# Will this change to a Trainium2 kernel pass its check?

The kernel runs 3 model parts in a row (fastc, vitl, phimoe) on the 8 cores of one Trainium2 chip. It is written with Tile and Bass and kept as a source tree under src/, which a build step joins into one file. The check builds it, runs it in the instruction-level simulator with the race detector on, and compares the outputs with a reference. The source before the change passes.

## The change

~~~diff
--- a/src/common/norms.py
+++ b/src/common/norms.py
@@ -42,44 +42,46 @@
     return list(range(tiles)) if alone else [k for j in range(half) for k in (half + j, j)]
 class Turner:
     def __init__(self, m, done, home, rows, p=None):
-        self.m, self.done, self.home, self.rows, self.p, self.free = m, done, home, rows, p or slice(0, 128), [None, None]
+        self.m, self.done, self.home, self.rows, self.p, self.free = m, done, home, rows, p or slice(0, 128), {}
         self.pitch = self.p.stop - self.p.start
-    def flip(self, src, tiles, xn=None):
+    def flip(self, src, tiles, xn=None, first=6):
         m, half, ticks = self.m, tiles // 2, []
         for i in range(2):
-            m.pe.wait(xn, self.free[i])
+            m.pe.wait(xn, self.free.get(first + i))
             for j in range(half):
-                to = m.arena.bank16(6 + i)[:, j * self.pitch : (j + 1) * self.pitch]
+                to = m.arena.bank16(first + i)[:, j * self.pitch : (j + 1) * self.pitch]
                 t = m.nc.tensor.transpose(to, src(i * half + j), m.const.ident[self.p, self.p])
             ticks.append(m.pe.did(t))
-        self.flipped = ticks
-        return ticks
-    def _bank(self, i, half):
-        return self.m.arena.bank16(6 + i)[:, 0 : half * self.pitch].rearrange("p (k t) -> p k t", t=self.pitch)
-    def plain(self, out, tiles, cols=None):
-        m, half, ticks, cols = self.m, tiles // 2, [], cols or slice(0, self.rows)
+        self.flipped = first, ticks
+        self.done.at(ticks[1], m.arena.pairs[first // 2])
+        return self.flipped
+    def _bank(self, b, half):
+        return self.m.arena.bank16(b)[:, 0 : half * self.pitch].rearrange("p (k t) -> p k t", t=self.pitch)
+    def _read(self, b, tick):
+        self.free[b] = tick
+        self.done.at(tick, self.m.arena.pairs[b // 2], self.home)
+    def plain(self, out, tiles, of=None):
+        m, half, ticks, (first, flipped) = self.m, tiles // 2, [], of or self.flipped
         for i, line in enumerate((m.act, m.dve)):
-            line.wait(self.flipped[i])
-            src, dst = self._bank(i, half)[:, :, cols], out[:, i * half : (i + 1) * half, :]
-            self.free[i] = line.did(m.nc.scalar.copy(out=dst, in_=src) if i == 0 else m.nc.vector.tensor_copy(out=dst, in_=src))
-            ticks += [self.free[i]] * half
-            self.done.at(self.free[i], m.arena.pairs[3], self.home)
+            line.wait(flipped[i])
+            src, dst = self._bank(first + i, half)[:, :, 0 : self.rows], out[:, i * half : (i + 1) * half, :]
+            t = line.did(m.nc.scalar.copy(out=dst, in_=src) if i == 0 else m.nc.vector.tensor_copy(out=dst, in_=src))
+            self._read(first + i, t)
+            ticks += [t] * half
         return ticks
     def scaled(self, out, tiles, gain, bias, func=ACT.Identity, alone=False):
-        m, half, ticks = self.m, tiles // 2, []
+        m, half, ticks, (first, flipped) = self.m, tiles // 2, [], self.flipped
         for i in range(2):
             by_act = i == 0 or alone or func != ACT.Identity
             line = m.act if by_act else m.dve
-            line.wait(self.flipped[i])
+            line.wait(flipped[i])
             for j in range(half):
-                k, src = i * half + j, self._bank(i, half)[:, j, 0 : self.rows]
+                k, src = i * half + j, self._bank(first + i, half)[:, j, 0 : self.rows]
                 if by_act:
                     t = m.nc.scalar.activation(out=out[:, k, :], in_=src, func=func, scale=gain(k), bias=bias(k))
                 else:
                     t = m.nc.vector.tensor_scalar(out[:, k, :], src, gain(k), bias(k), ALU.mult, ALU.add)
                 ticks.append(line.did(t))
-            self.free[i] = ticks[-1]
-            self.done.at(ticks[-1], m.arena.pairs[3], self.home)
-        self.done.at(self.flipped[1], m.arena.pairs[3])
+            self._read(first + i, ticks[-1])
         return ticks
 
--- a/src/fastc/attend.py
+++ b/src/fastc/attend.py
@@ -36,7 +36,7 @@
         m.pe.wait(rest, zero)
         a = Attention(m, 0.125, *items(m, f), f.rinv, m.const.tops)
         a.play(ORDER)
-        stay_warm(m, 8, a.pair_free[0])
+        stay_warm(m, 12, a.pair_free[0])
         m.act.did(nc.scalar.activation(out=f.rinv[:, 3:4], in_=m.const.half[0:ROWS, 0:1], func=m.fn.Silu))
         done.pe = [f.qT, f.kT, f.rest, f.V, m.const.tops, m.const.minus, m.const.ident, m.const.pick, *f.PT, *m.arena.pairs]
         done.act = [f.qT, f.rinv, m.const.half, *f.PT, *m.arena.pairs[2:]]
--- a/src/fastc/conv.py
+++ b/src/fastc/conv.py
@@ -4,21 +4,20 @@
 from src.common.norms import Turner, in_turn
 from src.common.warm import keep_warm, stay_warm
 from src.fastc.config import EPS, GROUPS, HALO, ROWS, TAPS, WINDOW
-def project(m, f, done, key, w, hT, order):
+def project(m, f, done, key, w, hT, order, bank):
     nc, pe, dve, made = m.nc, m.pe, m.dve, []
     for g in range(GROUPS):
-        add_row(m, m.arena.bank(4 + g)[0:ROWS, :], *f.row(key), ROWS)
+        add_row(m, m.arena.bank(bank + g)[0:ROWS, :], *f.row(key), ROWS)
     for g in range(GROUPS):
-        ps, ticks = m.arena.bank(4 + g)[0:ROWS, :], hT(g)
+        ps, ticks = m.arena.bank(bank + g)[0:ROWS, :], hT(g)
         for n, k in enumerate(order):
             pe.wait(ticks[k])
             last = nc.tensor.matmul(ps, lhsT=f.hT[:, g, k, :], rhs=w[:, k, :], start=False, stop=n == 3)
         made.append(pe.did(last))
     def add(g):
         dve.wait(made[g])
-        t = dve.did(nc.vector.tensor_tensor(f.x[:, g, :], m.arena.bank(4 + g)[0:ROWS, :], f.x[:, g, :], ALU.add))
-        if key == "b_pw2":
-            done.at(t, m.arena.pairs[2])
+        t = dve.did(nc.vector.tensor_tensor(f.x[:, g, :], m.arena.bank(bank + g)[0:ROWS, :], f.x[:, g, :], ALU.add))
+        done.at(t, m.arena.pairs[bank // 2])
         return f.x[:, g, :], t
     out = f.norm.norm_both(m, [lambda: add(0), lambda: add(1)], EPS)
     for g in range(GROUPS if key == "b_pw2" else 0):
@@ -55,16 +54,20 @@
         turner = Turner(m, done, f.hT, ROWS)
         for c in (slice(0, HALO), slice(HALO + WINDOW, 224)):
             zero = pool.did(nc.gpsimd.memset(f.u[:, :, c], 0.0))
+        mix_block = lambda g: lambda k: f.mix_got[:, g, 128 * k : 128 * k + 128]
+        mixT = {}
         def turned_mix(g):
-            turner.flip(lambda k: f.mix_got[:, g, 128 * k : 128 * k + 128], 4)
-            return turner.plain(f.hT[:, g, :, :], 4)
-        xn = project(m, f, done, "b_o", f.wo, turned_mix, in_turn(4))
+            if g == 0:
+                of = [turner.flip(mix_block(j), 4, first=first) for j, first in enumerate((6, 0))]
+                mixT.update((j, turner.plain(f.hT[:, j, :, :], 4, of[j])) for j in range(GROUPS))
+            return mixT[g]
+        xn = project(m, f, done, "b_o", f.wo, turned_mix, in_turn(4), 4)
         done.at(pe.now(), f.wo)
-        keep_warm(m, 7)
+        keep_warm(m, 6)
         hT = []
         for g in range(GROUPS):
             turner.flip(xn_block(g), 4, xn[g])
-            keep_warm(m, 3 if g else 6)
+            keep_warm(m, 2 if g else 6)
             hT.append(turner.scaled(f.hT[:, g, :, :], 4, lambda k: f.cols("g_c", k), lambda k: f.cols("b_c", k), alone=g == 0))
         made = gates = gated(m, f, hT)
         done.at(act.now(), f.gate, m.arena.pairs[0])
@@ -79,20 +82,18 @@
                     last = nc.tensor.matmul(ps, lhsT=f.u[:, t, c : c + 128], rhs=f.diag[:, t, j, :], start=j == 0, stop=j == TAPS - 1)
             conved.append((m.arena.bank(4 + g)[0:ROWS, :], pe.did(last)))
         xn = s.norm_both(m, [lambda: conved[0], lambda: conved[1]], EPS)
-        keep_warm(m, 4)
         def turned_dw(g):
             turner.flip(xn_block(g), 4, xn[g])
             keep_warm(m, 2, 3)
             return turner.scaled(f.hT[:, g, :, :], 4, lambda k: f.cols("g_dw", k), lambda k: f.cols("b_dw", k), ACT.Silu)
         done.at(pe.now(), f.u)
         done.at(gates, f.gate, f.u, m.arena.pairs[1])
-        pe.wait(xn[1])
-        project(m, f, done, "b_pw2", f.pw2, turned_dw, range(4))
+        project(m, f, done, "b_pw2", f.pw2, turned_dw, range(4), 0)
         done.at(pe.now(), f.hT)
-        stay_warm(m, 7)
+        stay_warm(m, 4)
         done.pe = [f.mix_got, m.const.ident, m.const.pick, f.rows, f.pw1, f.diag, f.pw2, *m.arena.pairs[0:3]]
         done.act = [f.late.cols]
-        done.dve = [f.x, *s.own(), f.late.cols, f.mask]
+        done.dve = [f.x, *s.own(), f.late.cols, f.mask, m.arena.pairs[2]]
         done.pool = [s.rstd, s.mv, m.const.half]
         done.at(zero, f.u)
 
~~~

## Review

The diff moves conv.py's project from fixed banks 4 and 5 to a bank argument and has Turner.flip use banks 0 and 1 for one mix block. This look reads src/fastc/conv.py around its hunks: which banks do gated, the convolution and project use, and which waits and done entries stand around them?

~~~text
$ cat -n src/fastc/conv.py | sed -n '1,80p'
1	from src.common.consts import add_row
2	from src.common.engines import Banks, section
3	from src.common.names import ACT, ALU
4	from src.common.norms import Turner, in_turn
5	from src.common.warm import keep_warm, stay_warm
6	from src.fastc.config import EPS, GROUPS, HALO, ROWS, TAPS, WINDOW
7	def project(m, f, done, key, w, hT, order):
8	    nc, pe, dve, made = m.nc, m.pe, m.dve, []
9	    for g in range(GROUPS):
10	        add_row(m, m.arena.bank(4 + g)[0:ROWS, :], *f.row(key), ROWS)
11	    for g in range(GROUPS):
12	        ps, ticks = m.arena.bank(4 + g)[0:ROWS, :], hT(g)
13	        for n, k in enumerate(order):
14	            pe.wait(ticks[k])
15	            last = nc.tensor.matmul(ps, lhsT=f.hT[:, g, k, :], rhs=w[:, k, :], start=False, stop=n == 3)
16	        made.append(pe.did(last))
17	    def add(g):
18	        dve.wait(made[g])
19	        t = dve.did(nc.vector.tensor_tensor(f.x[:, g, :], m.arena.bank(4 + g)[0:ROWS, :], f.x[:, g, :], ALU.add))
20	        if key == "b_pw2":
21	            done.at(t, m.arena.pairs[2])
22	        return f.x[:, g, :], t
23	    out = f.norm.norm_both(m, [lambda: add(0), lambda: add(1)], EPS)
24	    for g in range(GROUPS if key == "b_pw2" else 0):
25	        done.at(out[g], f.norm.xn[g])
26	    return out
27	def gated(m, f, hT):
28	    nc, pe, act, dve = m.nc, m.pe, m.act, m.dve
29	    gates, values, (rows, at) = Banks(m, (0, 1)), Banks(m, (2, 3)), f.row("b_pw1")
30	    for t in range(4):
31	        b = [gates.take(), values.take()]
32	        ps = [m.arena.bank(i)[:, 0:WINDOW] for i in b]
33	        nc.tensor.matmul(ps[1], lhsT=rows[:, t * 128 : t * 128 + 128], rhs=m.const.pick[:, at, 0:WINDOW], start=True, stop=False)
34	        for j, c in ((0, 512 + t * 128), (1, t * 128)):
35	            out = ps[j].rearrange("p (g t) -> p g t", g=GROUPS)
36	            for n, k in enumerate(in_turn(4)):
37	                pe.wait(hT[0][k], hT[1][k])
38	                last = nc.tensor.matmul(out, lhsT=f.pw1[:, k, c : c + 128], rhs=f.hT[:, :, k, :], start=j == 0 and n == 0, stop=n == 3)
39	            ready = pe.did(last)
40	            if j == 0:
41	                act.wait(ready)
42	                gate = act.did(nc.scalar.activation(out=f.gate[:, t, :], in_=ps[0], func=ACT.Tanh, scale=0.5, bias=f.gate_bias(t)))
43	                gates.give(b[0], gate)
44	        dve.wait(ready, gate)
45	        made = dve.did(nc.vector.scalar_tensor_tensor(f.u[:, t, HALO : HALO + WINDOW], f.gate[:, t, :], 1.0, ps[1], ALU.add, ALU.mult))
46	        values.give(b[1], made)
47	    dve.wait(made)
48	    for side, c in ((0, HALO), (1, WINDOW)):
49	        made = dve.did(nc.vector.tensor_scalar(f.u[:, :, c : c + HALO], f.u[:, :, c : c + HALO], f.mask[:, side : side + 1], None, ALU.mult))
50	    return made
51	def conv(m, f):
52	    nc, pe, act, dve, pool, s = m.nc, m.pe, m.act, m.dve, m.pool, f.norm
53	    xn_block = lambda g: lambda k: s.xn[g][:, 128 * k : 128 * k + 128]
54	    with section(m, "conv") as done:
55	        turner = Turner(m, done, f.hT, ROWS)
56	        for c in (slice(0, HALO), slice(HALO + WINDOW, 224)):
57	            zero = pool.did(nc.gpsimd.memset(f.u[:, :, c], 0.0))
58	        def turned_mix(g):
59	            turner.flip(lambda k: f.mix_got[:, g, 128 * k : 128 * k + 128], 4)
60	            return turner.plain(f.hT[:, g, :, :], 4)
61	        xn = project(m, f, done, "b_o", f.wo, turned_mix, in_turn(4))
62	        done.at(pe.now(), f.wo)
63	        keep_warm(m, 7)
64	        hT = []
65	        for g in range(GROUPS):
66	            turner.flip(xn_block(g), 4, xn[g])
67	            keep_warm(m, 3 if g else 6)
68	            hT.append(turner.scaled(f.hT[:, g, :, :], 4, lambda k: f.cols("g_c", k), lambda k: f.cols("b_c", k), alone=g == 0))
69	        made = gates = gated(m, f, hT)
70	        done.at(act.now(), f.gate, m.arena.pairs[0])
71	        keep_warm(m, 2, 5)
72	        pe.wait(made, zero)
73	        conved = []
74	        for g in range(GROUPS):
75	            for t in range(4):
76	                ps = m.arena.bank(4 + g)[:, t * 128 : t * 128 + 128]
77	                for j in range(TAPS):
78	                    c = g * ROWS + j
79	                    last = nc.tensor.matmul(ps, lhsT=f.u[:, t, c : c + 128], rhs=f.diag[:, t, j, :], start=j == 0, stop=j == TAPS - 1)
80	            conved.append((m.arena.bank(4 + g)[0:ROWS, :], pe.did(last)))
~~~

conv.py lines 29 to 43 put the gates in banks 0 and 1 and the values in 2 and 3; project held 4 and 5, and keep_warm stands between these uses. Hazards to weigh: warm-up writes into banks 0, 1, 6 or 7 while unread, b_pw2 adding in banks 0 and 1, the dropped pe.wait(xn[1]), pair 2's release. Which lines define and call the warm-up helpers named in the diff?

~~~text
$ grep -rnE 'keep_warm|stay_warm' src
src/vitl/project.py:5:from src.common.warm import keep_warm
src/vitl/project.py:38:        keep_warm(m, 9)
src/vitl/enter.py:4:from src.common.warm import keep_warm
src/vitl/enter.py:36:        keep_warm(m, 8)
src/common/warm.py:4:def stay_warm(m, n, free=None):
src/common/warm.py:6:    keep_warm(m, n - 1)
src/common/warm.py:8:def keep_warm(m, n, bank=0):
src/phimoe/prepare.py:3:from src.common.warm import idle_matmul, keep_warm
src/phimoe/prepare.py:41:        keep_warm(m, 4)
src/fastc/start.py:4:from src.common.warm import keep_warm
src/fastc/start.py:61:        keep_warm(m, 6)
src/fastc/start.py:67:        keep_warm(m, 2)
src/fastc/final.py:4:from src.common.warm import keep_warm
src/fastc/final.py:20:        keep_warm(m, 9 if g else 1)
src/fastc/conv.py:5:from src.common.warm import keep_warm, stay_warm
src/fastc/conv.py:63:        keep_warm(m, 7)
src/fastc/conv.py:67:            keep_warm(m, 3 if g else 6)
src/fastc/conv.py:71:        keep_warm(m, 2, 5)
src/fastc/conv.py:82:        keep_warm(m, 4)
src/fastc/conv.py:85:            keep_warm(m, 2, 3)
src/fastc/conv.py:92:        stay_warm(m, 7)
src/fastc/ffn.py:5:from src.common.warm import keep_warm
src/fastc/ffn.py:31:            keep_warm(m, 3 if g else warm, 3)
src/fastc/attend.py:4:from src.common.warm import keep_warm, stay_warm
src/fastc/attend.py:35:        keep_warm(m, 13)
src/fastc/attend.py:39:        stay_warm(m, 8, a.pair_free[0])
src/fastc/qkv.py:6:from src.common.warm import keep_warm
src/fastc/qkv.py:40:            keep_warm(m, 0 if g else 5, 3)
src/fastc/qkv.py:47:            keep_warm(m, 0 if g else 2, 4)
~~~

The grep answered where the helpers live: src/common/warm.py line 4 defines stay_warm and line 8 keep_warm with a default bank of 0. stay_warm follows b_pw2, which now sums in banks 0 and 1. Which bank, start flag and wait do the warm-up matmuls carry?

~~~text
$ cat -n src/common/warm.py | sed -n '1,40p'
1	def idle_matmul(m, out):
2	    pick = m.const.pick[:, :, :].rearrange("p j c -> p (j c)")
3	    return m.nc.tensor.matmul(out, lhsT=m.const.ident[:, :], rhs=pick[:, 0:512], start=True, stop=True)
4	def stay_warm(m, n, free=None):
5	    m.pe.wait(free)
6	    keep_warm(m, n - 1)
7	    m.pe.did(idle_matmul(m, m.arena.bank(0)))
8	def keep_warm(m, n, bank=0):
9	    for _ in range(n):
10	        idle_matmul(m, m.arena.bank(bank))
~~~

warm.py lines 1 to 10 show stay_warm(m, 4) with no free tick waits for nothing given and writes 512 columns of bank 0 with start=True; b_pw2's group 0 sum now sits in bank 0 until DVE's add(0). Where are wait, did, done.at and section defined?

~~~text
$ grep -rnE 'def (wait|did|at|now|section|give|take|bank|bank16|norm_both|add_row|own)\b|class (Banks|Line|Arena|Done|Engine|Section)|pairs *=|self\.pairs' src
src/common/arena.py:4:class Arena:
src/common/arena.py:9:        self.pairs = [nc.alloc_psum_tensor(f"banks{2 * i}{2 * i + 1}", [128, 2, BANK], F32) for i in range(4)]
src/common/arena.py:10:    def at(self, name, shape, dtype):
src/common/arena.py:22:    def bank(self, i):
src/common/arena.py:23:        return self.pairs[i // 2][:, i % 2, :]
src/common/arena.py:24:    def bank16(self, i):
src/common/engines.py:2:class Line:
src/common/engines.py:5:    def did(self, ins):
src/common/engines.py:9:    def wait(self, *ticks):
src/common/engines.py:17:    def now(self):
src/common/engines.py:19:class Done:
src/common/engines.py:22:    def at(self, tick, *tensors):
src/common/engines.py:26:def section(m, name):
src/common/engines.py:42:class Banks:
src/common/engines.py:45:    def take(self):
src/common/engines.py:50:    def give(self, b, tick):
src/common/consts.py:25:def add_row(m, out, rows, j, n, first=True, last=False):
src/common/norms.py:30:    def norm_both(self, m, made, eps):
src/common/norms.py:38:    def own(self):
~~~

The grep shows banks come from four raw PSUM tensors in arena.py line 9, and the ticks and sections lie in engines.py lines 2 to 50. Is a tick just a semaphore count, and does a section order its own engines beyond explicit waits?

~~~text
$ cat -n src/common/engines.py | sed -n '1,55p'
1	from contextlib import contextmanager
2	class Line:
3	    def __init__(self, sem, engine):
4	        self.engine, self.sem, self.n, self.seen = engine, sem, 0, {}
5	    def did(self, ins):
6	        ins.then_inc(self.sem, 1)
7	        self.n += 1
8	        return self, self.n
9	    def wait(self, *ticks):
10	        for tick in ticks:
11	            if tick is None:
12	                continue
13	            line, n = tick
14	            if self.seen.get(line, 0) < n:
15	                self.engine.wait_ge(line.sem, n)
16	                self.seen[line] = n
17	    def now(self):
18	        return self, self.n
19	class Done:
20	    def __init__(self):
21	        self.pe, self.act, self.dve, self.pool, self.more = [], [], [], [], {}
22	    def at(self, tick, *tensors):
23	        line, n = tick
24	        self.more.setdefault((line.sem, n), []).extend(tensors)
25	@contextmanager
26	def section(m, name):
27	    lines = {"pe": m.pe, "act": m.act, "dve": m.dve, "pool": m.pool}
28	    for line in lines.values():
29	        line.n, line.seen = 0, {}
30	    done, table = Done(), {}
31	    with m.tc.tile_critical(name=name, done=table):
32	        yield done
33	        for key, line in lines.items():
34	            tensors = getattr(done, key)
35	            assert line.n > 0 or not tensors, (name, key)
36	            if line.n:
37	                table.setdefault((line.sem, line.n), []).extend(whole(t) for t in tensors)
38	        for key, tensors in done.more.items():
39	            table.setdefault(key, []).extend(whole(t) for t in tensors)
40	def whole(t):
41	    return t[(slice(None),) * len(t.shape)]
42	class Banks:
43	    def __init__(self, m, banks):
44	        self.m, self.banks, self.turn, self.free = m, banks, 0, {}
45	    def take(self):
46	        b = self.banks[self.turn % len(self.banks)]
47	        self.turn += 1
48	        self.m.pe.wait(self.free.get(b))
49	        return b
50	    def give(self, b, tick):
51	        self.free[b] = tick
~~~

norms.py line 30 holds norm_both, which consumes add(0) and add(1) in project. Does norm_both make PE wait for DVE's reads of banks 0 and 1, and in which order does it call the two adds?

~~~text
$ cat -n src/common/norms.py | sed -n '1,80p'
1	from src.common.names import ACT, ALU, BF16, F32
2	class Norm:
3	    def __init__(self, m, name, rows, groups, width, first=0):
4	        self.rows, self.groups, self.width, self.p = rows, groups, width, slice(first, first + rows)
5	        self.parts = max(1, width // 512)
6	        at = m.arena.at
7	        self.stats = at(name + "_stats", [128, groups, self.parts, 6], F32)
8	        self.mv = at(name + "_mv", [128, groups, 2], F32)
9	        self.rstd = at(name + "_rstd", [128, groups], F32)
10	        self.xn = [at(f"{name}_xn{g}", [128, width], BF16) for g in range(groups)]
11	    def clear(self, m):
12	        return m.pool.did(m.nc.gpsimd.memset(self.mv[:, :, :], 1.0))
13	    def part(self, m, g, c, x, ready):
14	        m.dve.wait(ready)
15	        self.last = m.dve.did(m.nc.vector.bn_stats(out=self.stats[self.p, g, c, :], in_=x))
16	    def measure(self, m, g, eps):
17	        nc, dve, pool, p = m.nc, m.dve, m.pool, self.p
18	        dve.wait(self.last)
19	        dve.wait(dve.did(nc.vector.bn_aggr(out=self.mv[p, g, :], in_=self.stats[p, g, :, :])))
20	        pool.wait(dve.did(nc.vector.tensor_scalar(self.mv[p, g, 1:2], self.mv[p, g, 1:2], eps, None, ALU.add)))
21	        return pool.did(nc.gpsimd.tensor_tensor(self.rstd[:, g : g + 1], self.mv[:, g, 1:2], m.const.half[:, 0:1], ALU.pow))
22	    def rows_of(self, g):
23	        return self.mv[self.p, g, 0:1], self.rstd[self.p, g : g + 1]
24	    def apply(self, m, g, x, eps, root=None):
25	        m.dve.wait(root or self.measure(m, g, eps))
26	        return m.dve.did(m.nc.vector.tensor_scalar(self.xn[g][self.p, :], x, *self.rows_of(g), ALU.subtract, ALU.mult))
27	    def norm(self, m, g, x, eps, ready):
28	        self.part(m, g, 0, x, ready)
29	        return self.apply(m, g, x, eps)
30	    def norm_both(self, m, made, eps):
31	        x0, t = made[0]()
32	        self.part(m, 0, 0, x0, t)
33	        root = self.measure(m, 0, eps)
34	        x1, t1 = made[1]()
35	        first = self.apply(m, 0, x0, eps, root)
36	        self.part(m, 1, 0, x1, t1)
37	        return [first, self.apply(m, 1, x1, eps)]
38	    def own(self):
39	        return [self.stats, self.mv, self.rstd]
40	def in_turn(tiles, alone=False):
41	    half = tiles // 2
42	    return list(range(tiles)) if alone else [k for j in range(half) for k in (half + j, j)]
43	class Turner:
44	    def __init__(self, m, done, home, rows, p=None):
45	        self.m, self.done, self.home, self.rows, self.p, self.free = m, done, home, rows, p or slice(0, 128), [None, None]
46	        self.pitch = self.p.stop - self.p.start
47	    def flip(self, src, tiles, xn=None):
48	        m, half, ticks = self.m, tiles // 2, []
49	        for i in range(2):
50	            m.pe.wait(xn, self.free[i])
51	            for j in range(half):
52	                to = m.arena.bank16(6 + i)[:, j * self.pitch : (j + 1) * self.pitch]
53	                t = m.nc.tensor.transpose(to, src(i * half + j), m.const.ident[self.p, self.p])
54	            ticks.append(m.pe.did(t))
55	        self.flipped = ticks
56	        return ticks
57	    def _bank(self, i, half):
58	        return self.m.arena.bank16(6 + i)[:, 0 : half * self.pitch].rearrange("p (k t) -> p k t", t=self.pitch)
59	    def plain(self, out, tiles, cols=None):
60	        m, half, ticks, cols = self.m, tiles // 2, [], cols or slice(0, self.rows)
61	        for i, line in enumerate((m.act, m.dve)):
62	            line.wait(self.flipped[i])
63	            src, dst = self._bank(i, half)[:, :, cols], out[:, i * half : (i + 1) * half, :]
64	            self.free[i] = line.did(m.nc.scalar.copy(out=dst, in_=src) if i == 0 else m.nc.vector.tensor_copy(out=dst, in_=src))
65	            ticks += [self.free[i]] * half
66	            self.done.at(self.free[i], m.arena.pairs[3], self.home)
67	        return ticks
68	    def scaled(self, out, tiles, gain, bias, func=ACT.Identity, alone=False):
69	        m, half, ticks = self.m, tiles // 2, []
70	        for i in range(2):
71	            by_act = i == 0 or alone or func != ACT.Identity
72	            line = m.act if by_act else m.dve
73	            line.wait(self.flipped[i])
74	            for j in range(half):
75	                k, src = i * half + j, self._bank(i, half)[:, j, 0 : self.rows]
76	                if by_act:
77	                    t = m.nc.scalar.activation(out=out[:, k, :], in_=src, func=func, scale=gain(k), bias=bias(k))
78	                else:
79	                    t = m.nc.vector.tensor_scalar(out[:, k, :], src, gain(k), bias(k), ALU.mult, ALU.add)
80	                ticks.append(line.did(t))
~~~

engines.py lines 9 to 16 issue a wait_ge for the ticks that a line is given, and section opens one tile_critical (31); norms.py lines 30 to 37 make DVE and Pool wait, never PE. That leaves b_pw2's bank 0 open against stay_warm. The diff also alters flip's result and plain's third parameter: which callers outside conv.py use them?

~~~text
$ grep -rnE 'Turner\(|\.flip\(|\.plain\(|\.scaled\(|\.flipped|turner\.free|cols=' src
src/vitl/project.py:23:    turner.flip(lambda k: v.mix_got[:, k, :], 8)
src/vitl/project.py:24:    mixT = turner.plain(v.mixT[:, :, :], 8)
src/vitl/project.py:34:        turner = Turner(m, done, v.mixT, 128)
src/vitl/project.py:40:        turner.flip(lambda k: s.xn[0][:, 128 * k : 128 * k + 128], 8, xn)
src/vitl/project.py:42:        ticks = turner.scaled(v.hT, 8, lambda k: v.cols("g_m", k), lambda k: v.cols("b_m", k))
src/common/norms.py:55:        self.flipped = ticks
src/common/norms.py:59:    def plain(self, out, tiles, cols=None):
src/common/norms.py:62:            line.wait(self.flipped[i])
src/common/norms.py:73:            line.wait(self.flipped[i])
src/common/norms.py:83:        self.done.at(self.flipped[1], m.arena.pairs[3])
src/fastc/conv.py:55:        turner = Turner(m, done, f.hT, ROWS)
src/fastc/conv.py:59:            turner.flip(lambda k: f.mix_got[:, g, 128 * k : 128 * k + 128], 4)
src/fastc/conv.py:60:            return turner.plain(f.hT[:, g, :, :], 4)
src/fastc/conv.py:66:            turner.flip(xn_block(g), 4, xn[g])
src/fastc/conv.py:68:            hT.append(turner.scaled(f.hT[:, g, :, :], 4, lambda k: f.cols("g_c", k), lambda k: f.cols("b_c", k), alone=g == 0))
src/fastc/conv.py:84:            turner.flip(xn_block(g), 4, xn[g])
src/fastc/conv.py:86:            return turner.scaled(f.hT[:, g, :, :], 4, lambda k: f.cols("g_dw", k), lambda k: f.cols("b_dw", k), ACT.Silu)
src/fastc/ffn.py:27:        turner, hT = Turner(m, done, f.hT, ROWS), []
src/fastc/ffn.py:29:            turner.flip(lambda k: s.xn[g][:, 128 * k : 128 * k + 128], 4)
src/fastc/ffn.py:32:            hT.append(turner.scaled(f.hT[:, g, :, :], 4, lambda k: f.cols("g_" + tag, k), lambda k: f.cols("b_" + tag, k), alone=g == 0))
src/fastc/qkv.py:14:        turner, raw_in, rot_in, sent = Turner(m, done, f.hT, ROWS), {}, {}, {}
src/fastc/qkv.py:39:            turner.flip(lambda k: s.xn[g][:, 128 * k : 128 * k + 128], 4)
src/fastc/qkv.py:41:            hT = turner.scaled(f.hT[:, g, :, :], 4, lambda k: f.cols("g_a", k), lambda k: f.cols("b_a", k), alone=g == 0)
~~~

The listed callers outside conv.py pass neither cols nor first and ignore flip's result, so the new signature fits them. Still open is add(0) reading bank 0 against the warm-up matmul that overwrites it. By what rule does the race detector decide: a missing order, or only real overlap in time, and does it cover PSUM?

~~~text
$ grep -rnE '[Rr]ace.?detect|vector clock|happens.before|detect_race' docs
(library or docs, not printed)
~~~

The grep pointed to docs/trainium-docs/memories/02-psum.md, lines 189 and 206, where unordered accesses by two engines to one bank and quadrant are said to be reported. This look asks what exact rule applies there to a PE write against a DVE read.

~~~text
$ cat -n docs/trainium-docs/memories/02-psum.md | sed -n '178,215p'
(library or docs, not printed)
~~~

conv.py's last lines decide whether anything stands between b_pw2 and stay_warm. Which PE waits, done entries and PE instructions come after project's last matmul at lines 80 to 100?

~~~text
$ cat -n src/fastc/conv.py | sed -n '80,105p'
80	            conved.append((m.arena.bank(4 + g)[0:ROWS, :], pe.did(last)))
81	        xn = s.norm_both(m, [lambda: conved[0], lambda: conved[1]], EPS)
82	        keep_warm(m, 4)
83	        def turned_dw(g):
84	            turner.flip(xn_block(g), 4, xn[g])
85	            keep_warm(m, 2, 3)
86	            return turner.scaled(f.hT[:, g, :, :], 4, lambda k: f.cols("g_dw", k), lambda k: f.cols("b_dw", k), ACT.Silu)
87	        done.at(pe.now(), f.u)
88	        done.at(gates, f.gate, f.u, m.arena.pairs[1])
89	        pe.wait(xn[1])
90	        project(m, f, done, "b_pw2", f.pw2, turned_dw, range(4))
91	        done.at(pe.now(), f.hT)
92	        stay_warm(m, 7)
93	        done.pe = [f.mix_got, m.const.ident, m.const.pick, f.rows, f.pw1, f.diag, f.pw2, *m.arena.pairs[0:3]]
94	        done.act = [f.late.cols]
95	        done.dve = [f.x, *s.own(), f.late.cols, f.mask]
96	        done.pool = [s.rstd, s.mv, m.const.half]
97	        done.at(zero, f.u)
~~~

conv.py lines 90 to 92 show nothing but PE's own tick between project and stay_warm, and the PSUM page's line 206 says unordered accesses by two engines to one bank and quadrant raise an error. attend.py precedes with stay_warm, and mix block 1 now enters banks 0 and 1. What does attend release pairs 0 on?

~~~text
$ cat -n src/fastc/attend.py | sed -n '22,60p'
22	        for g in range(GROUPS):
23	            at = [WINDOW * k + ROWS * g for k in range(10)]
24	            pieces = [(PT[:, c : c + 128], f.V[:, k, 0:65]) for k, c in enumerate(at)]
25	            mixes.append((r, 65 * g, pieces, (ROWS, f.mix_send[:, r, :, :], GROUPS) if g else None))
26	    return maxes, rows, exps, mixes
27	def attend(m, f):
28	    nc, pool = m.nc, m.pool
29	    with section(m, "fc_attend") as done:
30	        by_core = f.kT[:, :].rearrange("p (r t) -> p r t", t=OWN)
31	        for j in range(2):
32	            rest = pool.did(nc.gpsimd.tensor_copy(out=f.rest[:, j, :].rearrange("p (r t) -> p r t", t=16), in_=by_core[:, :, 128 + 16 * j : 144 + 16 * j]))
33	        for PT in f.PT:
34	            zero = pool.did(nc.gpsimd.memset(PT[:, 10 * WINDOW :], 0.0))
35	        keep_warm(m, 13)
36	        m.pe.wait(rest, zero)
37	        a = Attention(m, 0.125, *items(m, f), f.rinv, m.const.tops)
38	        a.play(ORDER)
39	        stay_warm(m, 8, a.pair_free[0])
40	        m.act.did(nc.scalar.activation(out=f.rinv[:, 3:4], in_=m.const.half[0:ROWS, 0:1], func=m.fn.Silu))
41	        done.pe = [f.qT, f.kT, f.rest, f.V, m.const.tops, m.const.minus, m.const.ident, m.const.pick, *f.PT, *m.arena.pairs]
42	        done.act = [f.qT, f.rinv, m.const.half, *f.PT, *m.arena.pairs[2:]]
43	        done.dve = [f.part, m.const.tops, f.rinv, f.mix_send, m.arena.pairs[0], m.arena.pairs[1], m.arena.pairs[3]]
44	        done.pool = [f.kT, f.rest, *f.PT]
45	def to_owners(f):
46	    return swap(f.mix_got[0:ROWS, :, :].rearrange("p g (r c) -> p g r c", c=64), f.mix_send[:, :, :, :], "R p S g c -> S p g R c")
~~~

attend.py lines 41 and 43 answer the last question: pair 0 is released by PE's last tick and DVE's last tick. What stays open is b_pw2's bank 0 between DVE's add(0) and stay_warm's write. Does the run report these two unordered accesses?

## Verdict

1. The change moves b_pw2's sums from banks 4 and 5 to banks 0 and 1, flips mix block 1 through banks 0 and 1, and drops pe.wait(xn[1]).
2. Mix block 1: PE waits for plain's ticks before its b_o matmuls (conv.py 14), so keep_warm (63) and gated (29) write bank 0 only after both copies. Closed. attend.py 41 and 43 release pair 0 on PE and DVE. ACT's earlier reads there were not traced; likely safe.
3. add_row into banks 0 and 1: pe.wait(made, zero) (72) covers ACT's gate reads, because DVE waited for gate (44). Closed. Each flip waits for its own xn[g] (84), so the dropped wait costs nothing there.
4. Turner's callers in vitl, ffn.py and qkv.py pass neither cols nor first. Closed.
5. Greatest risk: DVE's add(0) reads bank 0 after made[0] (18, 19). stay_warm (92) then writes bank 0 with start=True (warm.py 3 to 10), and its free is None. Before, the sums lay in banks 4 and 5, apart from it. norm_both (norms.py 30 to 37) makes DVE and Pool wait, never PE; PE's later waits in group 1 are for xn[1], a DVE tick issued before add(0), and for ACT ticks; no line read makes any of these follow add(0). Line.wait issues wait_ge only for the ticks it is given (engines.py 9 to 16).
6. PSUM accesses of two engines to one bank and quadrant without order are reported, so the run ends in a data race, even if add(0) likely finishes first in time.

Forecast: data race.

## The check

~~~text
tile_stack_fastc_vitl_phimoe.py: 39 modules, 1882 lines
E   concourse.bass_interp.WorkerRaceCondition: Worker process crashed during simulation: 1 (exit code 1), 2 (exit code 1), 3 (exit code 1), 4 (exit code 1), 5 (exit code 1), 6 (exit code 1), 7 (exit code 1), 8 (exit code 1)
E   Worker 1 raised bass_rust.PsumBankConflict: PSUM bank conflict (core 0): PE WRITE(banks01) and the earlier DVE READ(banks01) both use PSUM bank 0, partitions 0-31, and nothing orders them: the earlier instruction is DVE instruction #162 and engine PE is only synchronized with DVE instructions through #161. Two engines may not access one 2048-byte PSUM bank within the same 32-partition quadrant at the same time, reads included and whether or not their bytes overlap (here partitions 0-83 on DVE and 0-127 on PE): the bank is one single-ported RAM per partition and the hardware does not arbitrate. On trn2 the NEFF runs to completion and NRT reports TRAINIUM_NC_ERROR_TYPE_PSUM_COLLISION (NRT_EXEC_COMPLETED_WITH_ERR, code 1004), a colliding read can return corrupted data and a colliding Activation or DVE write is mostly dropped; measured for every pairing of a PE write, an Activation read or write and a DVE read or write in one block, clean across quadrants and across banks. Order the two with a semaphore wait, or put them on different banks. (neuron-cc's scheduler fences such pairs, i
E   Prior Instruction I-1846 : DVE TensorTensor wait:S[did_pe]>=141 out=[dt.float32@timed_kernel/fc_x_112_set:[[1024, 84], [1, 512]]] in=[dt.float32@banks01_set:[[1024, 84], [1, 512]], dt.float32@timed_kernel/fc_x_112_set:[[1024, 84], [1, 512]]] op=AluOpType.add  update:S[did_dve]++1 layer=timed_kernel
E   Current Instruction I-1869 :  PE Matmult out=[dt.float32@banks01_set:[[1024, 128], [1, 512]]] in=[dt.bfloat16@timed_kernel/pick_96_set:[[672, 128], [1, 512]], dt.bfloat16@timed_kernel/ident_94_set:[[128, 128], [1, 128]]] start_tensor_calc=True stop_tensor_calc=True tile_size=(128, 128) tile_position=(0, 0)  layer=timed_kernel
E   Prior READ AP: PhysicalAccessPattern(ap=[[1024, 84], [1, 512]], offset=0, dtype=dt.float32, dynamic_ap_info=None, memref='banks01', memsetref='banks01_set', shape_register=None, bass_ap=None)
E   Current WRITE AP: PhysicalAccessPattern(ap=[[1024, 128], [1, 512]], offset=0, dtype=dt.float32, dynamic_ap_info=None, memref='banks01', memsetref='banks01_set', shape_register=None, bass_ap=None)
E   Prior Instruction Traceback:
E     File "test_sim_stack_fastc_vitl_phimoe.py", line 1161, in test_tile_stack_fastc_vitl_phimoe
E       _rtest()
E     File "test_sim_stack_fastc_vitl_phimoe.py", line 867, in test_tile_stack_fastc_vitl_phimoe
E       _ret = tile_stack_fastc_vitl_phimoe_kernel(tc, ins, outs)
E     File "src/main.py:12, in tile_stack_fastc_vitl_phimoe_kernel
E       schedule__run(common_machine__Machine(tc, ins, outs))
E     File "src/schedule.py:102, in schedule__run
E       schedule__fastc(m, f, v, h, stream)
E     File "src/schedule.py:41, in schedule__fastc
E       fastc_conv__conv(m, f)
E     File "src/fastc/conv.py:91, in fastc_conv__conv
E       fastc_conv__project(m, f, done, "b_pw2", f.pw2, turned_dw, range(4), 0)
E     File "src/fastc/conv.py:22, in fastc_conv__project
E       out = f.norm.norm_both(m, [lambda: add(0), lambda: add(1)], fastc_config__EPS)
E     File "src/common/norms.py:31, in norm_both
E       x0, t = made[0]()
E     File "src/fastc/conv.py:22, in <lambda>
E       out = f.norm.norm_both(m, [lambda: add(0), lambda: add(1)], fastc_config__EPS)
E     File "src/fastc/conv.py:19, in add
E       t = dve.did(nc.vector.tensor_tensor(f.x[:, g, :], m.arena.bank(bank + g)[0:fastc_config__ROWS, :], f.x[:, g, :], common_names__ALU.add))
E   Current Instruction Traceback:
E     File "test_sim_stack_fastc_vitl_phimoe.py", line 1161, in test_tile_stack_fastc_vitl_phimoe
E       _rtest()
E     File "test_sim_stack_fastc_vitl_phimoe.py", line 867, in test_tile_stack_fastc_vitl_phimoe
E       _ret = tile_stack_fastc_vitl_phimoe_kernel(tc, ins, outs)
E     File "src/main.py:12, in tile_stack_fastc_vitl_phimoe_kernel
E       schedule__run(common_machine__Machine(tc, ins, outs))
E     File "src/schedule.py:102, in schedule__run
E       schedule__fastc(m, f, v, h, stream)
E     File "src/schedule.py:41, in schedule__fastc
E       fastc_conv__conv(m, f)
E     File "src/fastc/conv.py:93, in fastc_conv__conv
E       common_warm__stay_warm(m, 4)
...
E       common_warm__idle_matmul(m, m.arena.bank(bank))
E     File "src/common/warm.py:3, in common_warm__idle_matmul
E       return m.nc.tensor.matmul(out, lhsT=m.const.ident[:, :], rhs=pick[:, 0:512], start=True, stop=True)
E   (The other workers' errors are in this exception's `raised`, and on stderr.)
1 failed
~~~

## Finding the cause

The run answered yes: PsumBankConflict names stay_warm's matmul, a PE write to bank 0, against DVE's add from conv.py, with PE synchronised only through DVE #161 while the add is #162. Does moving these warm-up writes to bank 3, which keep_warm already writes inside turned_dw, clear the conflict without a new wait?

The message names PE's idle matmul (start=True, 512 columns of bank 0, all 128 partitions) and DVE's earlier TensorTensor, which reads bank 0 on partitions 0 to 83. The change passes 0 as bank for b_pw2, so add(0) reads bank 0 after made[0]. stay_warm(m, 4) follows with no free tick, and keep_warm's default bank is 0 (warm.py lines 4 to 10). PE knows DVE only through instruction #161, and the add is #162. Before, b_pw2 used banks 4 and 5, so the same warm-up met no reader. Bank 3's last DVE reader is the value product in gated, and PE waited for the later tick made (pe.wait(made, zero)). turned_dw already warms on bank 3, and done.pe covers pairs[0:3] at PE's last tick.

~~~diff
--- a/src/common/warm.py
+++ b/src/common/warm.py
@@ -1,10 +1,10 @@
 def idle_matmul(m, out):
     pick = m.const.pick[:, :, :].rearrange("p j c -> p (j c)")
     return m.nc.tensor.matmul(out, lhsT=m.const.ident[:, :], rhs=pick[:, 0:512], start=True, stop=True)
-def stay_warm(m, n, free=None):
+def stay_warm(m, n, free=None, bank=0):
     m.pe.wait(free)
-    keep_warm(m, n - 1)
-    m.pe.did(idle_matmul(m, m.arena.bank(0)))
+    keep_warm(m, n - 1, bank)
+    m.pe.did(idle_matmul(m, m.arena.bank(bank)))
 def keep_warm(m, n, bank=0):
     for _ in range(n):
         idle_matmul(m, m.arena.bank(bank))
--- a/src/fastc/conv.py
+++ b/src/fastc/conv.py
@@ -90,7 +90,7 @@
         done.at(gates, f.gate, f.u, m.arena.pairs[1])
         project(m, f, done, "b_pw2", f.pw2, turned_dw, range(4), 0)
         done.at(pe.now(), f.hT)
-        stay_warm(m, 4)
+        stay_warm(m, 4, bank=3)
         done.pe = [f.mix_got, m.const.ident, m.const.pick, f.rows, f.pw1, f.diag, f.pw2, *m.arena.pairs[0:3]]
         done.act = [f.late.cols]
         done.dve = [f.x, *s.own(), f.late.cols, f.mask, m.arena.pairs[2]]
~~~

The conflict on bank 0 should vanish, because the closing warm-up writes bank 3 alone, whose DVE readers PE has already waited for. The build should accept the unchanged releases, and the check likely passes with the outputs matching the reference.

~~~text
tile_stack_fastc_vitl_phimoe.py: 39 modules, 1882 lines
Relative error of output 0 in the simulator: 3.694e-03
Relative error of output 1 in the simulator: 4.543e-03
Relative error of output 2 in the simulator: 5.692e-03
1 passed
~~~

The fix was run again with one part left out at a time (lines of the changed kernel):
- src/common/warm.py:4: needed; without it: E   NameError: name 'bank' is not defined
- src/common/warm.py:6: needed; without it: E   concourse.bass_interp.WorkerRaceCondition: Worker process crashed during simulation: 1 (exit code 1), 2 (exit code 1), 3 (exit code 1), 4 (exit code 1), 5 (exit code 1), 6 (exit code 1), 7 (exit c
- src/fastc/conv.py:93: needed; without it: E   concourse.bass_interp.WorkerRaceCondition: Worker process crashed during simulation: 1 (exit code 1), 2 (exit code 1), 3 (exit code 1), 4 (exit code 1), 5 (exit code 1), 6 (exit code 1), 7 (exit c

## Why

The change makes project sum b_pw2 in PSUM banks 0 and 1 instead of 4 and 5, while stay_warm(m, 4) in src/fastc/conv.py still writes bank 0 and waits for no tick. DVE's add(0), instruction #162, reads bank 0; PE was synchronised with DVE only through #161, so nothing ordered the warm-up matmul after that read, and the run raised PsumBankConflict. With the closing warm-up moved to bank 3, the check passed. Without the part at warm.py:6 or the one at conv.py:93, a WorkerRaceCondition came back, its printed text cut before any bank.

In these runs, conv's closing warm-up without a free tick held where its bank differed from both b_pw2 sum banks, and failed where it wrote the bank that add(0) reads.

Read before the verdict: src/fastc/conv.py:1-80, src/common/warm.py:1-40, src/common/engines.py:1-55, src/common/norms.py:1-80, docs/trainium-docs/memories/02-psum.md:178-215, src/fastc/conv.py:80-105, src/fastc/attend.py:22-60.
